# Will this change to a Trainium2 kernel pass its check?

The kernel runs 3 model parts in a row (nomic, lumina, bloom560) on the 8 cores of one Trainium2 chip. It is written with Tile and Bass and kept as a source tree under src/, which a build step joins into one file. The check builds it, runs it in the instruction-level simulator with the race detector on, and compares the outputs with a reference. The source before the change passes.

## The change

~~~diff
--- a/src/common/norm.py
+++ b/src/common/norm.py
@@ -1,4 +1,4 @@
-from src.common.names import ADD, EXP, LN, MUL, POW, SQUARE
+from src.common.names import ADD, EXP, IDENT, LN, MUL, POW, SQUARE
 class Norm:
     def __init__(self, k, x, c, sq, ln, r, nb, width, group, eps, banks):
         self.k, self.x, self.c, self.sq, self.ln, self.r = k, x, c, sq, ln, r
@@ -29,6 +29,19 @@
         self.deviations(ready)
         for b in range(0, self.nb, self.group):
             self.squares_of(b)
+    def apply(self, ready, gain, bias, out):
+        k, half, done = self.k, self.nb // 2, {}
+        k.act.wait(self.summed)
+        for b0 in (0, half):
+            c = self.c[:, b0 : b0 + half, :]
+            t = k.dve.do([ready], k.nc.vector.tensor_tensor, c, c, self.r.unsqueeze(1).to_broadcast([128, half, self.width]), MUL)
+            for b in range(b0, b0 + half):
+                scale, shift = gain[:, b : b + 1], bias[:, b : b + 1]
+                if b == b0:
+                    done[b] = k.act.do([t], k.nc.scalar.activation, out[:, b, :], self.c[:, b, :], IDENT, scale=scale, bias=shift)
+                else:
+                    done[b] = k.dve.do([t, self.summed], k.nc.vector.tensor_scalar, out[:, b, :], self.c[:, b, :], scale, shift, MUL, ADD)
+        return done
     def rstd_by_pool(self):
         k = self.k
         moved = k.free[self.banks[1]] = k.dve.do([self.squares], k.nc.vector.tensor_scalar, self.ln, self.var, 1.0 / (self.nb * 128), self.eps, MUL, ADD)
--- a/src/lumina/oproj.py
+++ b/src/lumina/oproj.py
@@ -36,8 +36,12 @@
             w.release(done)
         if o:
             norm.add(o - 1, xb[:, o - 1, :], cast)
-        ready = k.free[b] = dve.do([done], nc.vector.scalar_tensor_tensor, x[:, o, :], k.bank(b)[:, 0:OWN], gate[:, o : o + 1], xT[:, o % 6, :], MUL, ADD)
-        cast = act.do([ready], nc.scalar.copy, xb[:, o, :], x[:, o, :])
+        add = lambda out: dve.do([done], nc.vector.scalar_tensor_tensor, out, k.bank(b)[:, 0:OWN], gate[:, o : o + 1], xT[:, o % 6, :], MUL, ADD)
+        if o == KB - 1:
+            cast = add(xb[:, o, :])
+        ready = k.free[b] = add(x[:, o, :])
+        if o < KB - 1:
+            cast = act.do([ready], nc.scalar.copy, xb[:, o, :], x[:, o, :])
     norm.add(KB - 1, xb[:, KB - 1, :], cast)
     norm.center(ready)
     k.act.do([], nc.scalar.copy, k.at("b_x16")[:], x[:, 0:8, 0:16])
--- a/src/nomic/ffn.py
+++ b/src/nomic/ffn.py
@@ -1,5 +1,5 @@
 from src.common.linear import Weights, project
-from src.common.names import ADD, IDENT, MUL
+from src.common.names import ADD
 from src.common.norm import Norm
 from src.common.swiglu import SwiGLU
 from src.lumina import fold
@@ -11,6 +11,7 @@
     ffn = SwiGLU(k, "n", xb, k.t["n_xb"], Weights(k, "n_gate", 3, 2, 1024), Weights(k, "n_up", 3, 2, 1024), KB, FB, OWN, GROUP)
     for f in range(0, FB, GROUP):
         ffn.step(f)
+    nc.scalar.preload_act_table_set(k.EXP_LN)
     act.wait(pe.now)
     fold.take(k)
     w = Weights(k, "n_down", 3, 8, 256)
@@ -28,15 +29,14 @@
         if o:
             norm.add(o - 1, xb[:, o - 1, :], cast)
         fold.fold(k, o)
-        ready = k.free[b] = dve.do([done], nc.vector.scalar_tensor_tensor, x[:, o, :], k.bank(b)[:, 0:OWN], bias[:, o : o + 1], x[:, o, :], ADD, ADD)
-        cast = act.do([ready], nc.scalar.copy, xb[:, o, :], x[:, o, :])
+        add = lambda out: dve.do([done, k.t["n_res"]], nc.vector.scalar_tensor_tensor, out, k.bank(b)[:, 0:OWN], bias[:, o : o + 1], x[:, o, :], ADD, ADD)
+        if o == KB - 1:
+            cast = add(xb[:, o, :])
+        ready = k.free[b] = add(x[:, o, :])
+        if o < KB - 1:
+            cast = act.do([ready], nc.scalar.copy, xb[:, o, :], x[:, o, :])
     norm.add(KB - 1, xb[:, KB - 1, :], cast)
     norm.center(ready)
     fold.bias(k, 0)
-    dve.wait(norm.rstd())
-    y0T, gain, bias = k.at("n_y0T"), k.vec("nomic_g_m"), k.vec("nomic_b_m")
-    k.t["n_y0T"] = {}
-    for b in range(KB):
-        scaled = dve.tick(nc.vector.scalar_tensor_tensor(x[:, b, :], norm.c[:, b, :], gain[:, b : b + 1], norm.r, MUL, MUL))
-        k.t["n_y0T"][b] = act.do([scaled], nc.scalar.activation, y0T[:, b, :], x[:, b, :], IDENT, bias=bias[:, b : b + 1])
+    k.t["n_y0T"] = norm.apply(norm.rstd(), k.vec("nomic_g_m"), k.vec("nomic_b_m"), k.at("n_y0T"))
 
--- a/src/nomic/oproj.py
+++ b/src/nomic/oproj.py
@@ -1,5 +1,5 @@
 from src.common.linear import Weights, project
-from src.common.names import ADD, IDENT, MUL
+from src.common.names import ADD, MUL
 from src.common.norm import Norm
 from src.common.warm import warm
 from src.nomic.config import EPS, KB, OWN
@@ -19,16 +19,16 @@
             w.release(done)
         if o:
             norm.add(o - 1, xb[:, o - 1, :], cast)
+        if o == KB - 1:
+            cast = dve.do([done], nc.vector.tensor_tensor, xb[:, o, :], k.bank(b)[:, 0:OWN], ownT[:, o, :], ADD)
         ready = k.free[b] = dve.do([done], nc.vector.tensor_tensor, x[:, o, :], k.bank(b)[:, 0:OWN], ownT[:, o, :], ADD)
-        cast = act.do([ready], nc.scalar.copy, xb[:, o, :], x[:, o, :])
+        if o < KB - 1:
+            cast = act.do([ready], nc.scalar.copy, xb[:, o, :], x[:, o, :])
     norm.add(KB - 1, xb[:, KB - 1, :], cast)
     norm.center(ready)
     warm(k, 7, 4)
-    dve.wait(norm.rstd())
-    act.wait(norm.summed)
-    gain, bias = k.vec("nomic_g_a"), k.vec("nomic_b_a")
-    k.t["n_xb"] = {}
+    gain = k.vec("nomic_g_a")
+    k.t["n_xb"] = norm.apply(norm.rstd(), gain, k.vec("nomic_b_a"), xb)
     for b in range(KB):
-        scaled = dve.tick(nc.vector.scalar_tensor_tensor(x[:, b, :], norm.c[:, b, :], gain[:, b : b + 1], norm.r, MUL, MUL))
-        k.t["n_xb"][b] = act.do([scaled], nc.scalar.activation, xb[:, b, :], x[:, b, :], IDENT, bias=bias[:, b : b + 1])
+        k.t["n_res"] = k.pool.do([*k.t["n_xb"].values(), k.pool.now], nc.gpsimd.tensor_scalar, x[:, b, :], norm.c[:, b, :], gain[:, b : b + 1], None, MUL)
 
--- a/src/schedule.py
+++ b/src/schedule.py
@@ -35,18 +35,18 @@
         mod.product(k, 5)
     ex.send("mod", k.at("l_own")[:])
     with section(k, "nomic_tail"):
+        k.nc.scalar.preload_act_table_set(k.EXP_LN)
         heads.clear_max(k)
         l_inputs.tables(k)
         warm(k, 7, 2)
         oproj.run(k)
         ffn.run(k)
-        k.nc.scalar.preload_act_table_set(k.EXP_LN)
         z.run(k)
     ex.send("z", k.at("l_z")[:].rearrange("p b c -> p (b c)"))
     with section(k, "nomic_rows"):
         fold.split_bias(k)
         output.run(k)
-        warm(k, 5, 4)
+        warm(k, 5, 12)
     store_own_y0(k)
 def lumina(k, ex):
     with section(k, "lumina_qkv"):
~~~

## Review

The diff adds Norm.apply in src/common/norm.py, which scales norm.c in place and splits the outputs between the Activation and DVE objects. This read asks how c, r, summed, squares and rstd are set, and what ordering the Norm methods give before apply would touch c.

~~~text
$ cat -n src/common/norm.py | sed -n '1,70p'
1	from src.common.names import ADD, EXP, LN, MUL, POW, SQUARE
2	class Norm:
3	    def __init__(self, k, x, c, sq, ln, r, nb, width, group, eps, banks):
4	        self.k, self.x, self.c, self.sq, self.ln, self.r = k, x, c, sq, ln, r
5	        self.nb, self.width, self.group, self.eps = nb, width, group, eps
6	        self.banks = banks
7	        self.sum, self.var = (k.bank(b)[:, 0:width] for b in banks)
8	    def add(self, b, xb, ticket):
9	        k = self.k
10	        k.pe.wait(ticket, k.free[self.banks[0]] if b == 0 else None)
11	        inst = k.nc.tensor.matmul(self.sum, k.ones, xb, start=b == 0, stop=b == self.nb - 1)
12	        self.summed = k.pe.tick(inst)
13	    def deviations(self, ready):
14	        k, n, g = self.k, self.nb * 128, self.group
15	        k.dve.wait(ready, self.summed)
16	        self.centered, self.squared = {}, {}
17	        for b in range(0, self.nb, g):
18	            mean = self.sum.unsqueeze(1).to_broadcast([128, g, self.width])
19	            self.centered[b] = k.dve.tick(k.nc.vector.scalar_tensor_tensor(self.c[:, b : b + g, :], mean, -1.0 / n, self.x[:, b : b + g, :], MUL, ADD))
20	            self.squared[b] = k.act.do([self.centered[b]], k.nc.scalar.activation, self.sq[:, b : b + g, :], self.c[:, b : b + g, :], SQUARE)
21	        k.free[self.banks[0]] = self.centered[b]
22	    def squares_of(self, b):
23	        k = self.k
24	        k.pe.wait(self.squared[b], k.free[self.banks[1]] if b == 0 else None)
25	        for i in range(b, b + self.group):
26	            inst = k.nc.tensor.matmul(self.var, k.ones, self.sq[:, i, :], start=i == 0, stop=i == self.nb - 1)
27	        self.squares = k.pe.tick(inst)
28	    def center(self, ready):
29	        self.deviations(ready)
30	        for b in range(0, self.nb, self.group):
31	            self.squares_of(b)
32	    def rstd_by_pool(self):
33	        k = self.k
34	        moved = k.free[self.banks[1]] = k.dve.do([self.squares], k.nc.vector.tensor_scalar, self.ln, self.var, 1.0 / (self.nb * 128), self.eps, MUL, ADD)
35	        return k.pool.do([moved, k.pool.now], k.nc.gpsimd.tensor_tensor, self.r, self.ln, k.at("eps")[:, 2:3].to_broadcast([128, self.width]), POW)
36	    def rstd(self):
37	        k = self.k
38	        k.act.wait(self.squares)
39	        done = k.act.tick(k.nc.scalar.activation(self.ln, self.var, LN, scale=1.0 / (self.nb * 128), bias=k.eps[self.eps]))
40	        k.free[self.banks[1]] = done
41	        k.act.wait(done)
42	        return k.act.tick(k.nc.scalar.activation(self.r, self.ln, EXP, scale=-0.5))
~~~

The read showed add waits on its ticket, deviations writes c on DVE and squares it on Activation, and rstd ends on an Activation tick. The diff makes n_xb and n_y0T mix Activation and DVE tickets where all were Activation. Which lines use these entries, n_res, or other Norm scratch names?

~~~text
$ grep -rnE 'n_y0T|n_xb|n_res|"n_c|n_sq|Norm\(|EXP_LN|preload_act' src
src/bloom/norm.py:7:    n = Norm(k, x, k.at("b_c"), k.at("b_sq"), k.at("b_ln")[:], k.at("b_r")[:], KB, 16, KB, EPS, (1, 2))
src/schedule.py:43:        k.nc.scalar.preload_act_table_set(k.EXP_LN)
src/schedule.py:72:        k.nc.scalar.preload_act_table_set(k.EXP_TANH)
src/common/core.py:7:    EXP_LN, EXP_TANH = "natural_log_exp_and_others", "exp_and_others"
src/nomic/output.py:5:    y0T, y0 = k.at("n_y0T"), k.at("n_y0")
src/nomic/output.py:9:        pe.wait(k.t["n_y0T"][KB - 1], k.free[b])
src/nomic/inputs.py:34:        dst = k.at("n_cos" if name == "cos" else "n_sinr")[:, 5 * i : 5 * i + 5, :]
src/nomic/plan.py:8:        end(keep), ("n_cos", (128, KT, 32), BF), ("n_sin", (128, KT, 2, 32), BF), ("n_sinr", (128, KT, 32), BF), *((f"n_{n}{i}", (128, 6, 64), BF) for i in range(2) for n in ("raw", "rb", "rot")),
src/nomic/plan.py:13:        attn["n_pT0"].at, ("n_res", (128, KB, OWN), F32), ("n_ln", (128, OWN), F32), ("n_r", (128, OWN), F32), ("n_y0T", (128, KB, OWN), BF),
src/nomic/plan.py:14:        ("n_c", (128, KB, OWN), F32), ("n_sq", (128, KB, OWN), BF), ("n_xb", (128, KB, OWN), BF),
src/nomic/ffn.py:10:    x, xb = k.at("n_res"), k.at("n_xb")
src/nomic/ffn.py:11:    ffn = SwiGLU(k, "n", xb, k.t["n_xb"], Weights(k, "n_gate", 3, 2, 1024), Weights(k, "n_up", 3, 2, 1024), KB, FB, OWN, GROUP)
src/nomic/ffn.py:18:    norm = Norm(k, x, k.at("n_c"), k.at("n_sq"), k.at("n_ln")[:], k.at("n_r")[:], KB, OWN, 2, EPS, (2, 3))
src/nomic/ffn.py:37:    y0T, gain, bias = k.at("n_y0T"), k.vec("nomic_g_m"), k.vec("nomic_b_m")
src/nomic/ffn.py:38:    k.t["n_y0T"] = {}
src/nomic/ffn.py:41:        k.t["n_y0T"][b] = act.do([scaled], nc.scalar.activation, y0T[:, b, :], x[:, b, :], IDENT, bias=bias[:, b : b + 1])
src/nomic/qkv.py:41:    cos = k.at("n_cos")[:, t, :].unsqueeze(1).unsqueeze(1).to_broadcast([128, 3 * n, 2, 32])
src/nomic/oproj.py:8:    recv, ownT, x, xb = k.at("n_recv"), k.at("n_ownT"), k.at("n_res"), k.at("n_xb")
src/nomic/oproj.py:11:    norm = Norm(k, x, k.at("n_c"), k.at("n_sq"), k.at("n_ln")[:], k.at("n_r")[:], KB, OWN, 2, EPS, (2, 3))
src/nomic/oproj.py:30:    k.t["n_xb"] = {}
src/nomic/oproj.py:33:        k.t["n_xb"][b] = act.do([scaled], nc.scalar.activation, xb[:, b, :], x[:, b, :], IDENT, bias=bias[:, b : b + 1])
src/lumina/mod.py:4:    nc.scalar.preload_act_table_set(k.EXP_TANH)
src/lumina/oproj.py:27:    norm = Norm(k, x, k.at("l_c"), k.at("l_sq"), k.at("l_ln")[:], k.at("l_r")[:], KB, OWN, 3, EPS, (6, 7))
src/lumina/z.py:8:    y0T, xT = view(k.at("n_y0T")[:])[:, :, :, 0:64], k.at("l_xT")
src/lumina/z.py:9:    norm = Norm(k, xT, k.at("l_c6"), k.at("l_sq6"), k.at("l_ln")[:], k.at("l_r")[:], 6, OWN, 3, EPS, (0, 1))
src/lumina/z.py:11:        norm.add(b, y0T[:, b], k.t["n_y0T"][b])
src/lumina/z.py:13:            done = dve.do([k.t["n_y0T"][b]], nc.vector.tensor_copy, view(xT[:, b - 2 : b + 1, :]), y0T[:, b - 2 : b + 1])
~~~

The grep showed src/lumina/z.py line 13 waits on n_y0T[b] yet reads y0T blocks b-2 to b, and src/nomic/output.py line 9 waits on n_y0T[KB-1] and k.free[b], and on no other n_y0T ticket. Open hazard: a block written on Activation read under a DVE ticket. What in z.run stands ahead of the copy on DVE, and is it ordered after Activation?

~~~text
$ cat -n src/lumina/z.py | sed -n '1,45p'
1	from src.common.names import MUL
2	from src.common.norm import Norm
3	from src.lumina import fold
4	from src.lumina.config import EPS, OWN
5	def run(k):
6	    nc, dve = k.nc, k.dve
7	    view = lambda ap: ap.rearrange("p b (h j) -> p b h j", h=2)
8	    y0T, xT = view(k.at("n_y0T")[:])[:, :, :, 0:64], k.at("l_xT")
9	    norm = Norm(k, xT, k.at("l_c6"), k.at("l_sq6"), k.at("l_ln")[:], k.at("l_r")[:], 6, OWN, 3, EPS, (0, 1))
10	    for b in range(6):
11	        norm.add(b, y0T[:, b], k.t["n_y0T"][b])
12	        if b % 3 == 2:
13	            done = dve.do([k.t["n_y0T"][b]], nc.vector.tensor_copy, view(xT[:, b - 2 : b + 1, :]), y0T[:, b - 2 : b + 1])
14	    norm.center(done)
15	    fold.bias(k, 1)
16	    dve.wait(norm.rstd())
17	    for b in (0, 3):
18	        dve.tick(nc.vector.tensor_tensor(k.at("l_z")[:, b : b + 3, :], norm.c[:, b : b + 3, :], norm.r.unsqueeze(1).to_broadcast([128, 3, OWN]), MUL))
~~~

The grep gave the consumers of n_y0T, and line 9 of src/nomic/output.py names the last block alone. Hazards also open: n_res written by Pool, xb overwritten by apply, c scaled in place. Which blocks does output read on PE, and what PE waits come before them?

~~~text
$ cat -n src/nomic/output.py | sed -n '1,40p'
1	from src.common.names import BF
2	from src.nomic.config import KB
3	def run(k):
4	    nc, pe = k.nc, k.pe
5	    y0T, y0 = k.at("n_y0T"), k.at("n_y0")
6	    for h in range(2):
7	        b = 4 + h
8	        ps = k.bank(b, BF)[0:80, 0 : KB * 128].rearrange("p (b c) -> p b c", b=KB)
9	        pe.wait(k.t["n_y0T"][KB - 1], k.free[b])
10	        for i in range(KB):
11	            inst = nc.tensor.transpose(ps[:, i, :], y0T[:, i, 80 * h : 80 * h + 80], k.ident)
12	        done = pe.tick(inst)
13	        lane, copy = (k.act, nc.scalar.copy) if h else (k.dve, nc.vector.tensor_copy)
14	        lane.wait(done)
15	        k.free[b] = lane.tick(copy(y0[:, h, :], ps.rearrange("p b c -> p (b c)")))
~~~

The preceding grep found the name EXP_LN in src/common/core.py line 7. Whether do, tick and wait order a later reader transitively decides the mixed-ticket hazard. How do the engine objects count?

~~~text
$ cat -n src/common/core.py | sed -n '1,80p'
1	from src.common import consts
2	from src.common.arena import Arena
3	from src.common.lanes import Lane
4	from src.common.plan import KEPT, ONCE, SLOTS
5	from src.common.stream import Stream
6	class Core:
7	    EXP_LN, EXP_TANH = "natural_log_exp_and_others", "exp_and_others"
8	    def __init__(self, tc, ins, outs, base, plan):
9	        nc = tc.nc
10	        self.tc, self.nc, self.ins, self.outs = tc, nc, ins, outs
11	        self.marks, self.section = {}, None
12	        self.pe, self.act, self.dve, self.pool, self.sp = (
13	            Lane(tc, e, n) for e, n in ((nc.tensor, "pe"), (nc.scalar, "act"), (nc.vector, "dve"), (nc.gpsimd, "pool"), (nc.sync, "sp"))
14	        )
15	        self.arena = Arena(nc, base, plan)
16	        self.at, self.bank, self.free = self.arena.at, self.arena.bank, self.arena.bank_free
17	        self.stream = Stream(self, SLOTS, KEPT, ONCE)
18	        self.t = {}
19	    @property
20	    def ident(self):
21	        return self.at("ident")[:]
22	    @property
23	    def ones(self):
24	        return self.at("ones")[:]
25	    @property
26	    def eps(self):
27	        return {e: self.at("eps")[:, i : i + 1] for i, e in enumerate((1e-5, 1e-6))}
28	    def vec(self, name):
29	        return consts.vec(self, name)
~~~

src/lumina/z.py line 13 carries one ticket and nothing else for three blocks; src/nomic/output.py line 9 is preceded on PE by z's six norm.add waits if KB is 6. src/common/core.py line 3 imports Lane. How do Lane.do, wait and tick count, and can a DVE ticket cover Activation's write?

~~~text
$ cat -n src/common/lanes.py | sed -n '1,60p'
1	class Lane:
2	    def __init__(self, tc, engine, name):
3	        self.engine, self.name = engine, name
4	        self.sem, self.count, self.seen = tc.alloc_semaphore(name), 0, {}
5	    def tick(self, inst):
6	        inst.then_inc(self.sem, 1)
7	        self.count += 1
8	        return self, self.count
9	    def wait(self, *tickets):
10	        for ticket in tickets:
11	            source, count = ticket or (self, 0)
12	            if self.seen.get(source.name, 0) < count:
13	                self.engine.wait_ge(source.sem, count)
14	                self.seen[source.name] = count
15	    def do(self, tickets, call, *args, **kw):
16	        self.wait(*tickets)
17	        return self.tick(call(*args, **kw))
18	    @property
19	    def now(self):
20	        return self, self.count
21	class Load:
22	    def __init__(self, tc, name):
23	        self.sem, self.name, self.count = tc.alloc_semaphore(name), name, 0
24	    def tick(self, inst):
25	        inst.then_inc(self.sem, 16)
26	        self.count += 16
27	        return self, self.count
~~~

Lane.wait emits, for each ticket not yet seen, a wait on that ticket's own source semaphore, so a DVE ticket alone adds no wait on Activation's semaphore; the PE waits of norm.add in z do not hold DVE's copies. src/common/core.py line 15 builds Arena. Are n_y0T and n_res raw memory, or tiles that the libraries would order by themselves?

~~~text
$ cat -n src/common/arena.py | sed -n '1,60p'
1	from src.common.names import BF, F32
2	SLAB = 212_736
3	BYTES = {BF: 2, F32: 4}
4	class Buffer:
5	    def __init__(self, at, shape, dtype):
6	        self.at, self.shape, self.dtype = at, shape, dtype
7	        n = BYTES[dtype]
8	        for s in shape[1:]:
9	            n *= s
10	        self.end = at + (n + 31) // 32 * 32
11	def pack(at, *rows):
12	    out = {}
13	    for name, shape, dtype in rows:
14	        out[name] = Buffer(at, list(shape), dtype)
15	        at = out[name].end
16	    assert at <= SLAB, f"{name} ends at {at}"
17	    return out
18	def end(plan):
19	    return max(b.end for b in plan.values())
20	class Arena:
21	    def __init__(self, nc, base, plan):
22	        self.nc, self.base, self.plan = nc, base, plan
23	        self.tensors = {}
24	        self.psum = [nc.alloc_psum_tensor(f"banks{i}", [128, 1024], F32) for i in range(0, 8, 2)]
25	        self.bank_free = [None] * 8
26	    def at(self, name):
27	        if name not in self.tensors:
28	            b = self.plan[name]
29	            self.tensors[name] = self.nc.alloc_sbuf_tensor_at(name, b.shape, b.dtype, offset=self.base + b.at)
30	        return self.tensors[name]
31	    def bank(self, i, dtype=F32, n=1):
32	        ap = self.psum[i // 2][:, i % 2 * 512 : (i % 2 + n) * 512]
33	        return ap if dtype == F32 else ap.bitcast(dtype)
~~~

Arena.at places raw SBUF tensors at fixed offsets, with no tile tracking shown in those lines. The decisive count is KB in Nomic, since Norm.apply's half is nb // 2 and z copies blocks in threes. What are KB, OWN and GROUP there?

~~~text
$ grep -rnE '^(from|import|.*(KB|OWN|FB|GROUP|EPS).*=)' src/nomic/config.py
8:KB = D // 128
9:FB = FF // 128
13:OWN = 160
14:EPS = 1e-5
~~~

The grep gave KB as D // 128 and OWN as 160, but not D, and it did not show GROUP in that file. The value of D fixes half in Norm.apply and so which blocks Activation writes. What is D?

~~~text
$ cat -n src/nomic/config.py | sed -n '1,20p'
1	HEADS4 = ("core_b", "hbm")
2	SHARDS = {
3	    "nomic_w_q": (None, HEADS4),
4	    "nomic_w_k": (None, HEADS4),
5	    "nomic_w_v": (None, HEADS4),
6	}
7	T, D, FF = 1280, 768, 3072
8	KB = D // 128
9	FB = FF // 128
10	HEADS = 3
11	QT, KT = 5, 10
12	ITEMS = ((0, 0, 2), (0, 2, 5), (1, 0, 3), (1, 3, 5), (2, 0, 3), (2, 3, 4), (2, 4, 5))
13	OWN = 160
14	EPS = 1e-5
~~~

D is 768, so KB is 6 and half is 3: Activation writes n_y0T blocks 0 and 3, while z's copies carry the DVE tickets of blocks 2 and 5. Whether overlap in time or missing semaphore order is reported decides the result. Where do the libraries define race detection?

~~~text
$ grep -rnE '[Rr]ace.?(detect|cond)|detect_race|vector.?clock|happens.?before' lib/concourse
(library or docs, not printed)
~~~

The grep pointed to lib/concourse/race_detector.pyi, line 2, which names race_detector.rs, but it did not yet show its rule. Does the stub describe a report by missing semaphore order, or by simultaneous access in simulated time?

~~~text
$ cat -n lib/concourse/race_detector.pyi | sed -n '1,60p'
(library or docs, not printed)
~~~

The stub names completion proofs and clock keys, and one of the two cases of its PsumBankConflict is that two engines touch the same 32-partition quadrant of the same PSUM bank, reads included and whether or not the bytes overlap, with nothing ordering them, so order likely counts rather than time for SBUF too. src/nomic/ffn.py line 11 passes the mixed n_xb tickets to SwiGLU. What lies ahead in ffn on DVE, and which waits surround norm.c, x and xb?

~~~text
$ cat -n src/nomic/ffn.py | sed -n '1,42p'
1	from src.common.linear import Weights, project
2	from src.common.names import ADD, IDENT, MUL
3	from src.common.norm import Norm
4	from src.common.swiglu import SwiGLU
5	from src.lumina import fold
6	from src.nomic.config import EPS, FB, KB, OWN
7	GROUP = 3
8	def run(k):
9	    nc, pe, act, dve = k.nc, k.pe, k.act, k.dve
10	    x, xb = k.at("n_res"), k.at("n_xb")
11	    ffn = SwiGLU(k, "n", xb, k.t["n_xb"], Weights(k, "n_gate", 3, 2, 1024), Weights(k, "n_up", 3, 2, 1024), KB, FB, OWN, GROUP)
12	    for f in range(0, FB, GROUP):
13	        ffn.step(f)
14	    act.wait(pe.now)
15	    fold.take(k)
16	    w = Weights(k, "n_down", 3, 8, 256)
17	    bias = k.vec("nomic_b_a")
18	    norm = Norm(k, x, k.at("n_c"), k.at("n_sq"), k.at("n_ln")[:], k.at("n_r")[:], KB, OWN, 2, EPS, (2, 3))
19	    pe.wait(*ffn.done.values())
20	    for o in range(KB):
21	        if o % 2 == 0:
22	            w.take()
23	        b = o % 2
24	        pe.wait(k.free[b])
25	        done = pe.tick(project(k, k.bank(b)[:, 0:OWN], w, o % 2 * 128, lambda i: ffn.hid[:, i, :], FB))
26	        if o % 2:
27	            w.release(done)
28	        if o:
29	            norm.add(o - 1, xb[:, o - 1, :], cast)
30	        fold.fold(k, o)
31	        ready = k.free[b] = dve.do([done], nc.vector.scalar_tensor_tensor, x[:, o, :], k.bank(b)[:, 0:OWN], bias[:, o : o + 1], x[:, o, :], ADD, ADD)
32	        cast = act.do([ready], nc.scalar.copy, xb[:, o, :], x[:, o, :])
33	    norm.add(KB - 1, xb[:, KB - 1, :], cast)
34	    norm.center(ready)
35	    fold.bias(k, 0)
36	    dve.wait(norm.rstd())
37	    y0T, gain, bias = k.at("n_y0T"), k.vec("nomic_g_m"), k.vec("nomic_b_m")
38	    k.t["n_y0T"] = {}
39	    for b in range(KB):
40	        scaled = dve.tick(nc.vector.scalar_tensor_tensor(x[:, b, :], norm.c[:, b, :], gain[:, b : b + 1], norm.r, MUL, MUL))
41	        k.t["n_y0T"][b] = act.do([scaled], nc.scalar.activation, y0T[:, b, :], x[:, b, :], IDENT, bias=bias[:, b : b + 1])
~~~

The read showed that in src/nomic/ffn.py the final normalisation took each n_y0T ticket from Activation and that nothing follows it in run. SwiGLU's use of the mixed n_xb tickets was not read and stays open; does the run report the n_y0T race in z?

## Verdict

1. Norm.apply replaces the n_y0T loop in src/nomic/ffn.py. D is 768, so KB is 6 and half is 3. Activation writes blocks 0 and 3; DVE writes 1, 2, 4 and 5.
2. Before, ffn.py line 41 gave an Activation ticket for each block, so the ticket of block 2 or 5 also covered the earlier blocks.
3. src/lumina/z.py line 13 copies blocks b-2 to b on DVE, waiting on n_y0T[b] for b = 2 and 5. Both tickets are now DVE tickets. Lane.wait in src/common/lanes.py waits on that one semaphore, so nothing there orders the reads of blocks 0 and 3 after Activation's writes. DVE's last Activation wait, ready from rstd, precedes those writes. The PE waits of norm.add do not hold DVE.
4. Arena.at places raw SBUF, and the lines read show no ordering by the library. The detector stub speaks of proofs and clocks, so the missing order is likely reported even where timing is kind.
5. src/nomic/output.py line 9 names block 5 alone, but PE has already waited on all six tickets in z lines 10 and 11: closed.
6. Pool's n_res writes wait on the n_xb tickets, and the ffn additions wait on the last Pool ticket before DVE rewrites c: closed. The bias nomic_b_a is still added by the ffn additions (ffn.py line 31 before the change).
7. Open: SwiGLU's waits on n_xb, and the table preloads. The risk that weighs most is step 3: a data race on n_y0T blocks 0 and 3.

Forecast: data race.

## The check

~~~text
tile_stack_nomic_lumina_bloom560.py: 45 modules, 1743 lines
E   concourse.bass_interp.WorkerRaceCondition: Worker process crashed during simulation: 1 (exit code 1), 2 (exit code 1), 3 (exit code 1), 4 (exit code 1), 5 (exit code 1), 6 (exit code 1), 7 (exit code 1), 8 (exit code 1)
E   Worker 1 raised bass_rust.RaceCondition: Single-core race (core 0)
E   READ(timed_kernel/n_y0T_2421) without proper synchronization with prior op WRITE(timed_kernel/n_y0T_2421) which is Activation instruction #147, but this READ is only synchronized with Activation instructions through #146.
E   Prior Instruction I-2425 : ACT Activation wait:S[dve]>=216 out=[dt.bfloat16@timed_kernel/n_y0T_2421_set:[[960, 128], [1, 160]]] in=[dt.float32@timed_kernel/n_c_1582_set:[[960, 128], [1, 160]], dt.float32@timed_kernel/table_672_set+30:[[128, 128], [1, 1]], dt.float32@timed_kernel/table_672_set+24:[[128, 128], [1, 1]], 0] func=ActivationFunctionType.Identity  update:S[act]++1 layer=timed_kernel
E   Current Instruction I-2446 : DVE TensorCopy out=[dt.bfloat16@timed_kernel/l_xT_2435_set:[[768, 128], [1, 384]]] in=[dt.bfloat16@timed_kernel/n_y0T_2421_set:[[960, 128], [80, 6], [1, 64]]]  update:S[dve]++1 layer=timed_kernel
E   Prior WRITE AP: PhysicalAccessPattern(ap=[[960, 128], [1, 160]], offset=0, dtype=dt.bfloat16, dynamic_ap_info=None, memref='timed_kernel/n_y0T_2421', memsetref='timed_kernel/n_y0T_2421_set', shape_register=None, bass_ap=None)
E   Current READ AP: PhysicalAccessPattern(ap=[[960, 128], [80, 6], [1, 64]], offset=0, dtype=dt.bfloat16, dynamic_ap_info=None, memref='timed_kernel/n_y0T_2421', memsetref='timed_kernel/n_y0T_2421_set', shape_register=None, bass_ap=None)
E   Shadow view of prior WRITE:1505
E   Shadow view of current READ:1528
E   Prior Instruction Traceback:
E     File "test_sim_stack_nomic_lumina_bloom560.py", line 1161, in test_tile_stack_nomic_lumina_bloom560
E       _rtest()
E     File "test_sim_stack_nomic_lumina_bloom560.py", line 867, in test_tile_stack_nomic_lumina_bloom560
E       _ret = tile_stack_nomic_lumina_bloom560_kernel(tc, ins, outs)
E     File "src/main.py:8, in tile_stack_nomic_lumina_bloom560_kernel
E       schedule__run(tc, ins, outs)
E     File "src/schedule.py:176, in schedule__run
E       schedule__nomic(k, ex)
E     File "src/schedule.py:43, in schedule__nomic
E       nomic_ffn__run(k)
E     File "src/nomic/ffn.py:41, in nomic_ffn__run
E       k.t["n_y0T"] = norm.apply(norm.rstd(), k.vec("nomic_g_m"), k.vec("nomic_b_m"), k.at("n_y0T"))
E     File "src/common/norm.py:41, in apply
E       done[b] = k.act.do([t], k.nc.scalar.activation, out[:, b, :], self.c[:, b, :], common_names__IDENT, scale=scale, bias=shift)
E     File "src/common/lanes.py:17, in do
E       return self.tick(call(*args, **kw))
E   Current Instruction Traceback:
E     File "test_sim_stack_nomic_lumina_bloom560.py", line 1161, in test_tile_stack_nomic_lumina_bloom560
E       _rtest()
E     File "test_sim_stack_nomic_lumina_bloom560.py", line 867, in test_tile_stack_nomic_lumina_bloom560
E       _ret = tile_stack_nomic_lumina_bloom560_kernel(tc, ins, outs)
E     File "src/main.py:8, in tile_stack_nomic_lumina_bloom560_kernel
E       schedule__run(tc, ins, outs)
E     File "src/schedule.py:176, in schedule__run
E       schedule__nomic(k, ex)
E     File "src/schedule.py:44, in schedule__nomic
E       lumina_z__run(k)
E     File "src/lumina/z.py:13, in lumina_z__run
E       done = dve.do([k.t["n_y0T"][b]], nc.vector.tensor_copy, view(xT[:, b - 2 : b + 1, :]), y0T[:, b - 2 : b + 1])
E     File "src/common/lanes.py:17, in do
E       return self.tick(call(*args, **kw))
E   caused by RuntimeError: in instruction I-2446: OpDebugInfo(OpDebugInfoData { op_name: None, tensorizer_id: None, filename: Some("tile_stack_nomic_lumina_bloom560.py"), lineno: Some(61), bass_funcname: Some("common_lanes__Lane.do"), kernel_name: Some("test_tile_stack_nomic_lumina_bloom560:timed_kernel"), 
E   (The other workers' errors are in this exception's `raised`, and on stderr.)
1 failed
~~~

## Finding the cause

The run reported the n_y0T race: Activation instruction #147 writes block 0 and z.py line 13 reads it on DVE, synchronized with Activation only through #146. The mixed n_xb tickets also go to SwiGLU, which src/nomic/ffn.py line 4 imports from src/common/swiglu.py. Which of them does SwiGLU wait on?

~~~text
$ cat -n src/common/swiglu.py | sed -n '1,45p'
1	from src.common.linear import project
2	from src.common.names import ADD, MUL, TANH
3	class SwiGLU:
4	    def __init__(self, k, prefix, x, ready, gate, up, nk, nf, width, group):
5	        self.k, self.x, self.ready, self.gate, self.up = k, x, ready, gate, up
6	        self.nk, self.nf, self.width, self.group = nk, nf, width, group
7	        self.hid = k.at(f"{prefix}_hid")
8	        self.tanh, self.silu = ([k.at(f"{prefix}_{n}{i}") for i in range(2)] for n in ("tanh", "silu"))
9	        self.done, self.tanh_free, self.silu_free = {}, {}, {}
10	    def step(self, f):
11	        k, nc, i = self.k, self.k.nc, f // self.group % 2
12	        g, w = min(self.group, self.nf - f), self.width
13	        ps = [k.bank(b + i)[:, 0 : g * w].rearrange("p (n c) -> p n c", n=g) for b in (4, 6)]
14	        done = []
15	        for j, (weights, bank) in enumerate(((self.gate, 4 + i), (self.up, 6 + i))):
16	            k.pe.wait(k.free[bank])
17	            for n in range(g):
18	                c = (f + n) * 128
19	                if c % weights.cc == 0:
20	                    weights.take()
21	                if f == 0 and n == 0 and j == 0:
22	                    for b in range(self.nk):
23	                        k.pe.wait(self.ready[b])
24	                        inst = nc.tensor.matmul(ps[j][:, n, :], weights.at(b, 0), self.x[:, b, :], start=b == 0, stop=b == self.nk - 1)
25	                else:
26	                    inst = project(k, ps[j][:, n, :], weights, c % weights.cc, lambda b: self.x[:, b, :], self.nk)
27	                if (c + 128) % weights.cc == 0:
28	                    weights.release(k.pe.tick(inst))
29	                    inst = None
30	            done.append(k.pe.tick(inst) if inst is not None else k.pe.now)
31	        tanh, silu = self.tanh[i][:, 0:g, :], self.silu[i][:, 0:g, :]
32	        k.act.wait(done[0], self.tanh_free.get(i))
33	        t = k.act.tick(nc.scalar.activation(tanh, ps[0], TANH, scale=0.5))
34	        k.dve.wait(t)
35	        s = k.dve.tick(nc.vector.scalar_tensor_tensor(silu, tanh, 1.0, ps[0], ADD, MUL))
36	        self.tanh_free[i] = k.free[4 + i] = s
37	        k.dve.wait(s, done[1])
38	        self.done[f] = k.free[6 + i] = k.dve.tick(nc.vector.scalar_tensor_tensor(self.hid[:, f : f + g, :], silu, 0.5, ps[1], MUL, MUL))
~~~

SwiGLU line 23 waits on each of the nk n_xb tickets, which closes that open hazard. Activation now also reads n_c in Norm.apply, so z's DVE writes to l_xT matter if they share bytes. Where are l_xT, l_c6, l_sq6, l_ln, l_r and l_z placed?

~~~text
$ grep -rnE 'l_xT|l_c6|l_sq6|"l_ln"|"l_r"|"l_z"|n_y0T' src
src/schedule.py:45:    ex.send("z", k.at("l_z")[:].rearrange("p b c -> p (b c)"))
src/nomic/output.py:5:    y0T, y0 = k.at("n_y0T"), k.at("n_y0")
src/nomic/output.py:9:        pe.wait(k.t["n_y0T"][KB - 1], k.free[b])
src/nomic/plan.py:13:        attn["n_pT0"].at, ("n_res", (128, KB, OWN), F32), ("n_ln", (128, OWN), F32), ("n_r", (128, OWN), F32), ("n_y0T", (128, KB, OWN), BF),
src/nomic/ffn.py:41:    k.t["n_y0T"] = norm.apply(norm.rstd(), k.vec("nomic_g_m"), k.vec("nomic_b_m"), k.at("n_y0T"))
src/lumina/plan.py:8:        ("l_shift", (128, 12), BF), ("l_xT", (128, 6, OWN), BF), ("l_ln", (128, OWN), F32), ("l_r", (128, OWN), F32),
src/lumina/plan.py:16:        at, ("l_c6", (128, 6, OWN), F32), ("l_sq6", (128, 6, OWN), BF), ("l_z", (128, 6, OWN), BF),
src/lumina/oproj.py:25:    x, xT, xb, mT = k.at("l_res"), k.at("l_xT"), k.at("l_xb"), k.at("l_mT")
src/lumina/oproj.py:27:    norm = Norm(k, x, k.at("l_c"), k.at("l_sq"), k.at("l_ln")[:], k.at("l_r")[:], KB, OWN, 3, EPS, (6, 7))
src/lumina/oproj.py:48:    k.t["l_r"] = norm.rstd()
src/lumina/oproj.py:53:    done = dve.do([k.t["l_r"]], nc.vector.tensor_tensor, c, c, k.at("l_r")[:, cols].unsqueeze(1).to_broadcast([128, KB, n]), MUL)
src/lumina/z.py:8:    y0T, xT = view(k.at("n_y0T")[:])[:, :, :, 0:64], k.at("l_xT")
src/lumina/z.py:9:    norm = Norm(k, xT, k.at("l_c6"), k.at("l_sq6"), k.at("l_ln")[:], k.at("l_r")[:], 6, OWN, 3, EPS, (0, 1))
src/lumina/z.py:11:        norm.add(b, y0T[:, b], k.t["n_y0T"][b])
src/lumina/z.py:13:            done = dve.do([k.t["n_y0T"][b]], nc.vector.tensor_copy, view(xT[:, b - 2 : b + 1, :]), y0T[:, b - 2 : b + 1])
src/lumina/z.py:18:        dve.tick(nc.vector.tensor_tensor(k.at("l_z")[:, b : b + 3, :], norm.c[:, b : b + 3, :], norm.r.unsqueeze(1).to_broadcast([128, 3, OWN]), MUL))
~~~

The grep placed l_xT, l_ln and l_r in src/lumina/plan.py line 8, and l_c6, l_sq6 and l_z on line 16 from an offset called at that it did not show. Do these lines let l_c6 lie on the n_c bytes?

~~~text
$ cat -n src/lumina/plan.py | sed -n '1,45p'
1	from src.common.arena import pack
2	from src.common.names import BF, F32
3	from src.common.stream import matrix
4	from src.lumina.config import KB, KT, MOST, OWN, PARTS
5	def persist(at):
6	    return pack(
7	        at, ("l_cond", (128, 2, 12), F32), ("l_c12", (128, 12), BF), ("l_own", (128, 9), F32), ("l_mod", (128, 8, 9), F32), ("l_scale", (128, 2, 12), F32),
8	        ("l_shift", (128, 12), BF), ("l_xT", (128, 6, OWN), BF), ("l_ln", (128, OWN), F32), ("l_r", (128, OWN), F32),
9	    )
10	def folded(at):
11	    return pack(at, ("l_w", (128, 6, 576), BF), ("l_wt", (128, 576), F32), ("l_bias", (128, 576), BF), ("l_ones", (128, 128), BF))
12	def tables(at):
13	    return pack(at, ("l_cos", (128, KT, 32), BF), ("l_sin", (128, KT, 32), BF), ("l_gain", (128, 2, 64), BF), ("l_tabs", (128, 2, 2, KT, 64), BF))
14	def work(heads, at):
15	    front = pack(
16	        at, ("l_c6", (128, 6, OWN), F32), ("l_sq6", (128, 6, OWN), BF), ("l_z", (128, 6, OWN), BF),
17	        *((f"l_{n}{i}", s, t) for i in range(2) for n, s, t in (
18	            ("raw", (128, 6, 64), BF), ("ra", (128, 6, 64), BF), ("rb", (128, 6, 64), BF), ("rot", (128, 6, 64), BF),
19	            ("sqh", (128, 6, 64), BF), ("ss", (128, 6), F32), ("lnh", (128, 6), F32), ("rs", (128, 6), F32))),
20	    )
21	    attn = pack(at, ("l_pT0", (128, KT, 512), BF), ("l_pT1", (128, KT, 512), BF), ("b_keys", (128, 16, 2, 4, 64), BF))
22	    tail = pack(
23	        heads, ("l_res", (128, KB, OWN), F32), *((f"l_h{q}", (128, KB, n), BF) for q, (_, n) in enumerate(PARTS)), ("l_c", (128, KB, OWN), F32),
24	        *((f"l_{n}{i}", (128, 256), F32) for i in range(2) for n in ("tanh", "silu")), *((f"l_hid{i}", (128, 4, 256), BF) for i in range(2)),
25	    )
26	    over = {**pack(tail["l_tanh0"].at, ("l_mT", (128, KB, OWN), BF), ("l_sq", (128, KB, OWN), BF)), **pack(tail["l_h0"].at, ("l_xb", (128, KB, OWN), BF))}
27	    assert tail["l_hid1"].end <= attn["b_keys"].at and tail["l_res"].end <= at
28	    down = pack(attn["b_keys"].at, *((f"l_part{i}", (128, 8 * KB * MOST), BF) for i in range(2)))
29	    last = pack(tail["l_c"].at, *((f"l_{n}{i}", (128, KB, MOST), t) for n, t in (("y", F32), ("yT", BF)) for i in range(2)))
30	    sums = pack(tail["l_hid1"].end, ("l_s", (128, 4, KB * MOST), F32))
31	    return {**front, **attn, **tail, **over, **down, **last, **sums}
32	def loads_mod(ins):
33	    w = ins["lumina_w_mod"]
34	    return [("l_wmod", (128, 4, 384), [(0, w[u * 512 : u * 512 + 512, c * 384 : c * 384 + 384])]) for c in range(3) for u in range(3)]
35	def loads(ins):
36	    qkv = []
37	    for u in range(4):
38	        rows = slice(u * 384, u * 384 + 384)
39	        qkv.append(("l_qkv", (128, 3, 576), [(192 * i, ins[f"lumina_w_{n}"][rows, :]) for i, n in enumerate("kqv")]))
40	    ffn = [unit for n in ("gate", "up", "down") for unit in matrix(f"l_{n}", ins[f"lumina_w_{n}"], 4, 512)]
41	    return qkv, matrix("l_o", ins["lumina_w_o"], 4, 512), ffn
~~~

Those lines put l_c6 in a work region whose offset they do not show; z's deviations write it only after norm.summed, which PE reached after all six n_y0T tickets. In nomic/oproj DVE and Pool now write n_xb and n_res. What lay on those bytes in src/nomic/plan.py before?

~~~text
$ cat -n src/nomic/plan.py | sed -n '1,35p'
1	from src.common.arena import end, pack
2	from src.common.names import BF, F32
3	from src.common.stream import matrix
4	from src.nomic.config import FB, KB, KT, OWN, QT
5	def work(at):
6	    keep = pack(at, ("n_own", (80, 2, 768), BF), ("n_ownT", (128, KB, OWN), BF))
7	    front = pack(
8	        end(keep), ("n_cos", (128, KT, 32), BF), ("n_sin", (128, KT, 2, 32), BF), ("n_sinr", (128, KT, 32), BF), *((f"n_{n}{i}", (128, 6, 64), BF) for i in range(2) for n in ("raw", "rb", "rot")),
9	        ("n_xT", (128, KB, KT * 128), BF), ("n_x0", (128, 5, 768), BF), ("n_x1", (128, 5, 768), BF),
10	    )
11	    attn = pack(end(keep), ("n_mix", (128, QT, 192), BF), ("n_send", (96, 8, OWN), BF), ("n_pT0", (128, KT, 384), BF), ("n_pT1", (128, KT, 384), BF))
12	    tail = pack(
13	        attn["n_pT0"].at, ("n_res", (128, KB, OWN), F32), ("n_ln", (128, OWN), F32), ("n_r", (128, OWN), F32), ("n_y0T", (128, KB, OWN), BF),
14	        ("n_c", (128, KB, OWN), F32), ("n_sq", (128, KB, OWN), BF), ("n_xb", (128, KB, OWN), BF),
15	        ("n_hid", (128, FB, OWN), BF), *((f"n_{n}{i}", (128, 3, OWN), F32) for i in range(2) for n in ("tanh", "silu")),
16	        ("n_y0", (80, 2, 768), BF),
17	    )
18	    return {**keep, **front, **attn, **tail}
19	def loads(ins):
20	    ffn = []
21	    for c in range(3):
22	        for n in ("gate", "up"):
23	            ffn += matrix(f"n_{n}", ins[f"nomic_w_{n}"][:, c * 1024 : c * 1024 + 1024], 2, 1024)
24	    return matrix("n_o", ins["nomic_w_o"], 8, 256, 96), ffn + matrix("n_down", ins["nomic_w_down"], 8, 256)
~~~

The plan puts n_res, n_y0T, n_c and n_xb one after another from n_pT0 without overlap among themselves, so the reported race needs no moved bytes. Lane.wait accepts several tickets. Does the check pass once z's copy waits on the ticket of each block that it reads?

The race detector names DVE TensorCopy I-2446 (src/lumina/z.py line 13) reading n_y0T after Activation instruction #147 (I-2425, written in Norm.apply, src/common/norm.py line 41) while synchronized with Activation only through #146. KB is 6, so apply has half = 3 and gives blocks 0 and 3 to Activation and the others to DVE. The copy reads blocks b-2 to b but waits on the ticket of b alone, at b = 2 and b = 5. In the old loop in src/nomic/ffn.py all six tickets came from Activation, so the last covered the earlier ones; now tickets 2 and 5 count the DVE semaphore and do not cover Activation's writes of blocks 0 and 3. The branch on b == b0 in Norm.apply set it off; block 3 has the same gap at b = 5.

~~~diff
--- a/src/lumina/z.py
+++ b/src/lumina/z.py
@@ -10,7 +10,7 @@
     for b in range(6):
         norm.add(b, y0T[:, b], k.t["n_y0T"][b])
         if b % 3 == 2:
-            done = dve.do([k.t["n_y0T"][b]], nc.vector.tensor_copy, view(xT[:, b - 2 : b + 1, :]), y0T[:, b - 2 : b + 1])
+            done = dve.do([k.t["n_y0T"][i] for i in range(b - 2, b + 1)], nc.vector.tensor_copy, view(xT[:, b - 2 : b + 1, :]), y0T[:, b - 2 : b + 1])
     norm.center(done)
     fold.bias(k, 1)
     dve.wait(norm.rstd())
~~~

The check should likely pass: the copies at b = 2 and b = 5 then wait on Activation's tickets for blocks 0 and 3 as well as on the DVE tickets. No cycle is expected, since Activation's writes wait on DVE multiplies that are issued before the copies.

~~~text
tile_stack_nomic_lumina_bloom560.py: 45 modules, 1743 lines
Relative error of output 0 in the simulator: 3.199e-03
Relative error of output 1 in the simulator: 3.838e-03
Relative error of output 2 in the simulator: 6.000e-03
1 passed
~~~

## Why

Norm.apply in src/common/norm.py made Activation write n_y0T blocks 0 and 3 and DVE write the other four. The copy in src/lumina/z.py line 13 read three blocks on DVE but waited on the last block's ticket alone, now a count of the DVE semaphore. The changed kernel's run raised RaceCondition: the read was synchronized with Activation only through #146, while #147 wrote block 0. With all three blocks' tickets in that wait, the check passed. That patch covered both copies, so the runs do not isolate block 3. In these runs z's copy failed where a DVE ticket left Activation's write uncovered, and held where its tickets covered the writing engine's count for each block read, as one Activation ticket did before the change and three tickets did in the version that passed.

Read before the verdict: src/common/norm.py:1-70, src/lumina/z.py:1-45, src/nomic/output.py:1-40, src/common/core.py:1-80, src/common/lanes.py:1-60, src/common/arena.py:1-60, src/nomic/config.py:1-20, lib/concourse/race_detector.pyi:1-60, src/nomic/ffn.py:1-42.
